# Will this change to a Trainium2 kernel pass its check?

The kernel runs 3 model parts in a row (electra, cnx2, lstm) on the 8 cores of one Trainium2 chip. It is written with Tile and Bass and kept as a source tree under src/, which a build step joins into one file. The check builds it, runs it in the instruction-level simulator with the race detector on, and compares the outputs with a reference. The source before the change passes.

## The change

~~~diff
--- a/src/common/arena.py
+++ b/src/common/arena.py
@@ -21,6 +21,8 @@
             start += nbytes(shape, dtype)
         assert start <= TOTAL, (plan[-1][0], start)
         return start
+    def share(self, name, shape, dtype):
+        self.at[name] = self.nc.dram_tensor(name, list(shape), dtype, addr_space="Shared")
     def __getitem__(self, name):
         return self.at[name]
     def pair_of(self, ap):
--- a/src/common/exchange.py
+++ b/src/common/exchange.py
@@ -10,11 +10,11 @@
         self.sent = Line(env.tc, f"{self.name}_out{len(self.outs) or ''}", env.nc.gpsimd.remote_dma_broadcast_local_sem_inc)
         self.outs.append(self.sent)
         env.transfers.append(self.sent)
-    def send(self, env, dst, src, kind, pattern, **sizes):
+    def send(self, env, dst, src, kind, pattern, shared=False, **sizes):
         if self.renew and self.sent.n:
             self.own(env)
         env.nc.gpsimd.remote_dma_broadcast_einops(dst, src, self.arrived.sem, self.sent.sem, sizes=sizes or None, **{kind: pattern})
-        self.arrived.n += ARRIVED
+        self.arrived.n += ARRIVED * (2 if shared else 1)
         self.sent.n += self.sent.step
         return self.arrived.n
     def close(self, s, dst, src):
--- a/src/common/map.py
+++ b/src/common/map.py
@@ -14,6 +14,7 @@
     work = max(a.stack(bridge, electra.FRONT), a.stack(bridge, electra.BACK), a.stack(state, cnx2.WORK))
     cweights = a.stack(work, cnx2.WEIGHTS)
     assert a.stack(work, lstm.POST) <= cweights
-    end = a.stack(cweights, lstm.RECUR + lstm.STORED)
-    assert end <= TOTAL
+    assert a.stack(cweights, lstm.RECUR) <= TOTAL
+    for t in electra.SHARED + lstm.SHARED:
+        a.share(*t)
 
--- a/src/electra/leave.py
+++ b/src/electra/leave.py
@@ -34,7 +34,7 @@
         i, self.i = self.i, self.i + 1
         a, cols = self.env.arena, slice(128 * i, 128 * i + 128)
         s.need(self.env.nc.gpsimd, "e_y0")
-        self.mail.send(self.env, a["e_y0all"][:, :, cols], a["e_y0"][:, cols], "repeat", "R p f -> S p R f")
+        self.mail.send(self.env, a["e_y0all"][:, :, cols], a["e_y0"][:, cols], "repeat", "R p f -> S p R f", shared=True)
         if i == 3:
             self.mail.close(s, ["e_y0all"], ["e_y0"])
 def store(env):
--- a/src/electra/plan.py
+++ b/src/electra/plan.py
@@ -22,5 +22,6 @@
     ("e_nT", (128, 4, KEEP), BF16), ("e_hid", (128, 16, KEEP), BF16),
 ]
 ROWS = [("e_rows", (1, 6, D), BF16)]
-KEPT = [("e_y0", (KEEP, D), BF16), ("e_y0all", (KEEP, HEADS, D), BF16)]
+KEPT = [("e_y0", (KEEP, D), BF16)]
+SHARED = [("e_y0all", (KEEP, HEADS, D), BF16)]
 
--- a/src/lstm/last.py
+++ b/src/lstm/last.py
@@ -2,12 +2,11 @@
 from concourse.alu_op_type import AluOpType as Op
 from src.common.exchange import Mail
 from src.common.pe import linger, transpose
-from src.lstm.config import SLOTS, UNITS
-from src.lstm.post import HALF, Post
+from src.lstm.config import SLOTS
+from src.lstm.post import Post
 Act = mybir.ActivationFunctionType
-BLOCK = 64
 class Last(Post):
-    banks = {"project": (0, 0), "flip": (0, 1), "up": (0, 0), "turn": ((1, 1), (0, 1), (1, 1)), "down": ((3, 0), (2, 0), (2, 1)), "total": ((3, 1), (0, 0))}
+    banks = {"project": (0, 0), "flip": (0, 1), "up": (0, 0), "turn": ((1, 1), (0, 1), (1, 0)), "down": ((3, 0), (2, 0), (2, 1)), "total": (0, 0)}
     root = "act"
     def __init__(self, *args):
         super().__init__(*args)
@@ -36,6 +35,12 @@
         if end == SLOTS:
             self.note("up", (s.pe, s.pe(mm)))
             s.done(s.pe, s.pe.n, "l_X", "l_wmup")
+    def scale(self):
+        super().scale()
+        a, s, r = self.a, self.s, self.r
+        self.need(self.nc.vector, "scale")
+        m = s.dve(self.nc.vector.tensor_scalar_mul(a["l_diag"][0:r, 0:r], a["ident"][0:r, 0:r], a["l_mv"][0:r, self.ring, 2:3]))
+        self.note("diag", (s.dve, m))
     def finish(self):
         a, nc, s, r, i = self.a, self.nc, self.s, self.r, self.ring
         ps, mv = a.banks[self.banks["up"][0]][0:r, self.banks["up"][1], :], a["l_mv"][0:r, i, :]
@@ -43,38 +48,38 @@
         self.need(nc.vector, "up", "scale")
         self.before("turned", nc.vector, 2)
         self.before("hid_read", nc.scalar, 2)
+        self.before("hid_read", nc.vector, 2)
         for e in (nc.scalar, nc.vector):
             self.before("p_sent", e, 2)
-        s.need(nc.vector, "l_sums")
-        z = []
-        for c in cols:
-            zf = s.dve(nc.vector.scalar_tensor_tensor(out=a["l_zf"][0:r, c], in0=a["l_sums"][0:r, c], scalar=mv[:, 0:1], in1=ps[:, c], op0=Op.mult, op1=Op.add))
-            s.dve.hold(nc.vector, zf)
-            z.append(s.dve(nc.vector.tensor_scalar_mul(a["l_z"][0:r, i, c], a["l_zf"][0:r, c], mv[:, 2:3])))
-        s.give(self.banks["up"], s.dve, zf)
-        hid = [self.hidden(m, cols[m], z[m]) for m in range(2)]
+        s.need(nc.vector, "l_sums", "l_bmup")
+        s.need(nc.scalar, "l_bmup")
+        z = [s.dve(nc.vector.scalar_tensor_tensor(out=a["l_z"][0:r, i, c], in0=a["l_sums"][0:r, c], scalar=mv[:, 0:1], in1=ps[:, c], op0=Op.mult, op1=Op.add)) for c in cols]
+        s.give(self.banks["up"], s.dve, z[2])
+        self.need(nc.tensor, "diag")
+        hid = [self.hidden(m, cols[m], z[m]) for m in range(3)]
         self.env.stream.hold(nc.tensor, "l_wmdown")
         banks = [s.take(bank)[0:r, :] for bank in self.banks["down"]]
         for m in range(3):
-            if m == 1:
-                hid.append(self.hidden(2, cols[2], z[2]))
-            s.act.hold(nc.tensor, hid[m])
-            w = a["l_wmdown"][:, m, :].rearrange("p (s n f) -> p n s f", s=8, n=3)
+            hid[m][0].hold(nc.tensor, hid[m][1])
             for n in range(3):
-                mm = nc.tensor.matmul(banks[n].rearrange("p (s f) -> p s f", s=8), lhsT=a["l_hid"][:, i, m, 0:r], rhs=w[:, n], start=m == 0, stop=m == 2)
+                mm = nc.tensor.matmul(banks[n], lhsT=a["l_hid"][:, i, m, 0:r], rhs=a["l_wmdown"][:, m, 512 * n:512 * n + 512], start=m == 0, stop=m == 2)
                 if m == 2:
                     self.leave(n, banks[n], s.pe(mm))
-        s.done(s.pe, s.pe.n, "l_hid", "l_wmdown", "l_z", "ident")
+        s.done(s.pe, s.pe.n, "l_hid", "l_wmdown", "l_z", "l_diag")
         s.done(s.act, s.act.n, "l_hid", "l_bmup", "l_psend")
-        s.done(s.dve, s.dve.n, "l_z", "l_zf", "l_mv", "l_sums", "l_psend")
+        s.done(s.dve, s.dve.n, "l_z", "l_mv", "l_sums", "l_psend", "l_diag", "l_hid")
     def hidden(self, m, cols, z):
         a, nc, s, r, bank = self.a, self.nc, self.s, self.r, self.banks["turn"][m]
-        ps = s.take(bank)[:, 0:r]
+        ps, out, b = s.take(bank)[:, 0:r], a["l_hid"][:, self.ring, m, 0:r], a["l_bmup"][:, m:m + 1]
         s.dve.hold(nc.tensor, z)
-        s.pe.hold(nc.scalar, s.pe(transpose(self.env, ps, a["l_z"][0:r, self.ring, cols], a["ident"][0:r, 0:r])))
-        s.need(nc.scalar, "l_bmup")
-        h = s.act(nc.scalar.activation(a["l_hid"][:, self.ring, m, 0:r], ps, Act.Relu, bias=a["l_bmup"][:, m:m + 1]))
-        s.give(bank, s.act, h)
+        mark = s.pe(transpose(self.env, ps, a["l_z"][0:r, self.ring, cols], a["l_diag"][0:r, 0:r]))
+        if m == 1:
+            s.pe.hold(nc.vector, mark)
+            h = (s.dve, s.dve(nc.vector.tensor_scalar(out=out, in0=ps, scalar1=b, scalar2=0.0, op0=Op.add, op1=Op.max)))
+        else:
+            s.pe.hold(nc.scalar, mark)
+            h = (s.act, s.act(nc.scalar.activation(out, ps, Act.Relu, bias=b)))
+        s.give(bank, *h)
         return h
     def leave(self, n, ps, mark):
         a, nc, s, r = self.a, self.nc, self.s, self.r
@@ -86,25 +91,5 @@
             s.pe.hold(nc.vector, mark)
             line, m = s.dve, s.dve(nc.vector.tensor_copy(out=out, in_=ps))
         s.give(self.banks["down"][n], line, m)
-        line.hold(nc.gpsimd, m)
-        dst = a["l_precv"][0:r, self.g, :, BLOCK * n:BLOCK * n + BLOCK]
-        self.note("precv", (self.p_mail.arrived, self.p_mail.send(self.env, dst, out, "rearrange", "R p (S f) -> S p R f")))
-    def total(self):
-        a, nc, s, g, r = self.a, self.nc, self.s, self.g, self.r
-        linger(self.env, s, (1, 0), (self.p_mail.sent, self.p_mail.sent.n), 1)
-        self.need(nc.tensor, "precv")
-        self.before("o_sent", nc.vector, 2)
-        for h, bank in enumerate(self.banks["total"]):
-            c = slice(HALF * h, HALF * h + HALF)
-            ps = s.take(bank)[0:r, 0:HALF]
-            self.bias(ps, "l_bmd", c)
-            for k in range(8):
-                mm = nc.tensor.matmul(ps, lhsT=a["ident"][0:r, 0:r], rhs=a["l_precv"][0:r, g, k, c], start=False, stop=k == 7)
-            s.pe.hold(nc.vector, s.pe(mm))
-            m = s.dve(nc.vector.tensor_tensor(out=a["l_own"][0:r, self.ring, c], in0=ps, in1=a["l_xo"][0:r, g, c], op=Op.add))
-            s.dve.hold(nc.gpsimd, m)
-            arrived = self.o_mail.send(self.env, a[f"l_out{g}"][0:r, :, c], a["l_own"][0:r, self.ring, c], "repeat", "R p f -> S p R f")
-        s.done(self.o_mail.arrived, arrived, f"l_out{g}")
-        s.done(s.pe, s.pe.n, "l_precv", "ident", "l_bmd", "ones")
-        s.done(s.dve, s.dve.n, "l_own", "l_xo")
+        self.note(f"part{n}_", (line, m))
 
--- a/src/lstm/layer.py
+++ b/src/lstm/layer.py
@@ -11,11 +11,11 @@
 Act = mybir.ActivationFunctionType
 FILL = {
     0: "rows 0, spin 6", 1: "rows 1, spin 6", 2: "rows 2, columns, spin 6", 3: "spin 8", 4: "0.project, spin 2, 0.flip", 5: "bias, gain 0 12, spin 4",
-    6: "sums 0 12", 7: "0.up 0 12", 8: "0.turn, spin 1, 1.project", 9: "1.flip, 0.down 0 1", 10: "0.down 2, spin 4", 11: "1.up 0 6, 2.project 0, spin 4",
+    6: "sums 0 12", 7: "0.up 0 12", 8: "0.turn, spin 1, 1.project", 9: "1.flip, 0.down 0 1", 10: "0.down 2, spin 4", 11: "1.up 0 6, 2.project 0, spin 3",
 }
 LEE = {1: "y0", 2: "y0", 3: "y0", 4: "y0", 5: "0.share_x", 10: "1.share_x", 11: "0.share_parts"}
-TAIL = """2.project 1, 1.up 6 9, 2.flip, 2.share_x, sqrt, 1.up 9 12, 0.total, 0.share_out, spin 2, 1.turn, 1.down 0, 2.up 0 6, 1.down 1, 2.up 6 12,
-    1.down 2, 1.share_parts, 2.finish, 1.total, 1.share_out, 2.total"""
+TAIL = """2.project 1, 1.up 6 9, 2.flip, 2.share_x, sqrt, 1.up 9 12, 0.total, spin 2, 1.turn, 1.down 0 1, 2.up 0 6, 1.down 2, 1.share_parts,
+    0.share_out, 2.up 6 12, 2.finish, 2.share_parts, 1.total, 1.share_out, 2.total, 2.share_out"""
 RESIDUAL = {1: 0, 2: 1, 7: 2}
 STORES = {6: "e_y0all", 7: "l_y1r"}
 class Stages:
--- a/src/lstm/plan.py
+++ b/src/lstm/plan.py
@@ -19,7 +19,7 @@
     ("l_xres", (128, 2, UNITS), F32), ("l_xo", (128, 3, UNITS), F32),
     ("l_st", (128, 2, 6), F32), ("l_stall", (128, 2, 8, 6), F32), ("l_mv", (128, 2, 8), F32),
     ("l_psend", (128, 2, H), BF16), ("l_precv", (128, 3, 8, UNITS), BF16),
-    ("l_own", (128, 2, UNITS), BF16),
+    ("l_own", (128, 2, UNITS), BF16), ("l_diag", (128, 128), BF16),
 ]
-STORED = [(f"l_out{g}", (128, 8, UNITS), BF16) for g in range(3)]
+SHARED = [(f"l_out{g}", (128, 8, UNITS), BF16) for g in range(3)]
 
--- a/src/lstm/post.py
+++ b/src/lstm/post.py
@@ -204,7 +204,7 @@
     def share_out(self):
         r = self.r
         self.need(self.nc.gpsimd, "own")
-        m = self.o_mail.send(self.env, self.a[f"l_out{self.g}"][0:r, :, :], self.a["l_own"][0:r, self.ring, :], "repeat", "R p f -> S p R f")
+        m = self.o_mail.send(self.env, self.a[f"l_out{self.g}"][0:r, :, :], self.a["l_own"][0:r, self.ring, :], "repeat", "R p f -> S p R f", shared=True)
         self.s.done(self.o_mail.arrived, m, f"l_out{self.g}")
         self.note("o_sent", (self.o_mail.sent, self.o_mail.sent.n))
         self.s.done(self.o_mail.sent, self.o_mail.sent.n, "l_own")
~~~

## Review

The diff rewrites the hunks of src/lstm/last.py and drops its own total and the share of the third group. This look reads lines 1-80 of the file before the change: which tiles, banks, notes and waits did the last group use?

~~~text
$ cat -n src/lstm/last.py | sed -n '1,80p'
1	from concourse import mybir
2	from concourse.alu_op_type import AluOpType as Op
3	from src.common.exchange import Mail
4	from src.common.pe import linger, transpose
5	from src.lstm.config import SLOTS, UNITS
6	from src.lstm.post import HALF, Post
7	Act = mybir.ActivationFunctionType
8	BLOCK = 64
9	class Last(Post):
10	    banks = {"project": (0, 0), "flip": (0, 1), "up": (0, 0), "turn": ((1, 1), (0, 1), (1, 1)), "down": ((3, 0), (2, 0), (2, 1)), "total": ((3, 1), (0, 0))}
11	    root = "act"
12	    def __init__(self, *args):
13	        super().__init__(*args)
14	        self.second = Mail(self.env, "l_x2")
15	    def share_x(self):
16	        a, env, r, i = self.a, self.env, self.r, self.ring
17	        x, xT = self.X(), a["l_xT"][:, i, :, :].rearrange("p h r -> p (h r)")
18	        half = lambda mail, h: mail.send(env, x[:, 6 * h:6 * h + 6, :], xT[:, r * h:r * h + r], "repeat", "R (k q) f -> S (q R) k f", k=6, q=16)
19	        self.need(self.nc.gpsimd, "xT", "st")
20	        half(self.x_mail, 0)
21	        m = self.x_mail.send(env, a["l_stall"][0:r, i, :, :], a["l_st"][0:r, i, :], "repeat", "R p f -> S p R f")
22	        self.note("x", (self.x_mail.arrived, m))
23	        self.note("x_sent", (self.x_mail.sent, self.x_mail.sent.n))
24	        self.note("xb", (self.second.arrived, half(self.second, 1)))
25	    def up(self, first, end):
26	        a, nc, s, bank, x = self.a, self.nc, self.s, self.banks["up"], self.X()
27	        if first == 0:
28	            self.scale()
29	            linger(self.env, s, (1, 0), s.board[f"x_sent{self.g}"][0], 2)
30	        else:
31	            self.need(nc.tensor, "xb")
32	        self.need(nc.tensor, "x")
33	        ps = (s.take(bank) if first == 0 else a.banks[bank[0]][:, bank[1], :])[0:self.r, 0:384]
34	        for k in range(first, end):
35	            mm = nc.tensor.matmul(ps, lhsT=x[:, k, :], rhs=a["l_wmup"][:, k, :], start=k == 0, stop=k == SLOTS - 1)
36	        if end == SLOTS:
37	            self.note("up", (s.pe, s.pe(mm)))
38	            s.done(s.pe, s.pe.n, "l_X", "l_wmup")
39	    def finish(self):
40	        a, nc, s, r, i = self.a, self.nc, self.s, self.r, self.ring
41	        ps, mv = a.banks[self.banks["up"][0]][0:r, self.banks["up"][1], :], a["l_mv"][0:r, i, :]
42	        cols = [slice(128 * m, 128 * m + 128) for m in range(3)]
43	        self.need(nc.vector, "up", "scale")
44	        self.before("turned", nc.vector, 2)
45	        self.before("hid_read", nc.scalar, 2)
46	        for e in (nc.scalar, nc.vector):
47	            self.before("p_sent", e, 2)
48	        s.need(nc.vector, "l_sums")
49	        z = []
50	        for c in cols:
51	            zf = s.dve(nc.vector.scalar_tensor_tensor(out=a["l_zf"][0:r, c], in0=a["l_sums"][0:r, c], scalar=mv[:, 0:1], in1=ps[:, c], op0=Op.mult, op1=Op.add))
52	            s.dve.hold(nc.vector, zf)
53	            z.append(s.dve(nc.vector.tensor_scalar_mul(a["l_z"][0:r, i, c], a["l_zf"][0:r, c], mv[:, 2:3])))
54	        s.give(self.banks["up"], s.dve, zf)
55	        hid = [self.hidden(m, cols[m], z[m]) for m in range(2)]
56	        self.env.stream.hold(nc.tensor, "l_wmdown")
57	        banks = [s.take(bank)[0:r, :] for bank in self.banks["down"]]
58	        for m in range(3):
59	            if m == 1:
60	                hid.append(self.hidden(2, cols[2], z[2]))
61	            s.act.hold(nc.tensor, hid[m])
62	            w = a["l_wmdown"][:, m, :].rearrange("p (s n f) -> p n s f", s=8, n=3)
63	            for n in range(3):
64	                mm = nc.tensor.matmul(banks[n].rearrange("p (s f) -> p s f", s=8), lhsT=a["l_hid"][:, i, m, 0:r], rhs=w[:, n], start=m == 0, stop=m == 2)
65	                if m == 2:
66	                    self.leave(n, banks[n], s.pe(mm))
67	        s.done(s.pe, s.pe.n, "l_hid", "l_wmdown", "l_z", "ident")
68	        s.done(s.act, s.act.n, "l_hid", "l_bmup", "l_psend")
69	        s.done(s.dve, s.dve.n, "l_z", "l_zf", "l_mv", "l_sums", "l_psend")
70	    def hidden(self, m, cols, z):
71	        a, nc, s, r, bank = self.a, self.nc, self.s, self.r, self.banks["turn"][m]
72	        ps = s.take(bank)[:, 0:r]
73	        s.dve.hold(nc.tensor, z)
74	        s.pe.hold(nc.scalar, s.pe(transpose(self.env, ps, a["l_z"][0:r, self.ring, cols], a["ident"][0:r, 0:r])))
75	        s.need(nc.scalar, "l_bmup")
76	        h = s.act(nc.scalar.activation(a["l_hid"][:, self.ring, m, 0:r], ps, Act.Relu, bias=a["l_bmup"][:, m:m + 1]))
77	        s.give(bank, s.act, h)
78	        return h
79	    def leave(self, n, ps, mark):
80	        a, nc, s, r = self.a, self.nc, self.s, self.r
~~~

The old finish scaled z on the vector engine (line 53) and transposed with ident (line 74); line 29 lingers on bank (1, 0), which the diff now gives to turn of group 2. This look reads src/lstm/post.py, named by the import at line 6: how do need, before and the bank tables work?

~~~text
$ cat -n src/lstm/post.py | sed -n '1,80p'
1	from concourse import bass, mybir
2	from concourse.alu_op_type import AluOpType as Op
3	from src.common import norm
4	from src.common.pe import transpose
5	from src.lstm.config import BATCH, EPS, MID, SLOTS, UNITS, weight_slot
6	Act = mybir.ActivationFunctionType
7	HALF = UNITS // 2
8	RINGS = {"project": (3, 1), "flip": (2, 0), "up": (3, 0), "turn": (2, 1), "down": ((3, 0), (2, 0), (2, 1)), "total": (3, 1)}
9	class Post:
10	    banks, root = RINGS, "pool"
11	    def __init__(self, env, s, g, steps, x_mail, p_mail, o_mail):
12	        self.env, self.s, self.g, self.a, self.nc, self.steps = env, s, g, env.arena, env.nc, steps
13	        self.r, self.ring = BATCH * len(steps), g % 2
14	        self.x_mail, self.p_mail, self.o_mail = x_mail, p_mail, o_mail
15	    def note(self, key, *marks):
16	        self.s.note(f"{key}{self.g}", *marks)
17	    def need(self, engine, *keys):
18	        self.s.need(engine, *(f"{key}{self.g}" for key in keys))
19	    def before(self, key, engine, n=1):
20	        if self.g >= n:
21	            self.s.need(engine, f"{key}{self.g - n}")
22	    def residual(self):
23	        a, g, r, row = self.a, self.g, self.r, BATCH * self.steps[0]
24	        rows = slice(row % 128, row % 128 + r)
25	        src = a["l_y1r"][rows, row // 128, bass.ds(self.env.pid["pool"] % 4 * UNITS, UNITS)]
26	        self.s.need(self.nc.gpsimd, f"l_y1r{row // 128}")
27	        self.before("xo_made", self.nc.gpsimd, 2)
28	        if rows.start:
29	            self.s.pool.hold(self.nc.gpsimd, self.s.pool.n)
30	        self.note("xres", (self.s.pool, self.s.pool(self.nc.gpsimd.tensor_copy(out=a["l_xres"][0:r, self.ring, :], in_=src))))
31	        if rows.start:
32	            self.s.pool.hold(self.nc.gpsimd, self.s.pool.n)
33	        self.s.done(self.s.pool, self.s.pool.n, "l_xres")
34	    def bias(self, ps, name, cols=slice(0, UNITS)):
35	        a = self.a
36	        self.env.stream.hold(self.nc.tensor, name)
37	        self.nc.tensor.matmul(ps, lhsT=a["ones"][0:1, 0:ps.shape[0]], rhs=a[name][:, cols], start=True, stop=False)
38	    def keep(self, step):
39	        a, s, k = self.a, self.s, BATCH * self.steps.index(step)
40	        if k == 0:
41	            self.before("kept_read", self.nc.vector)
42	        m = s.dve(self.nc.vector.tensor_copy(out=a["l_tr"][:, :, k:k + BATCH], in_=a["l_hT"][:, step + 1, :].rearrange("p (c b) -> p c b", b=BATCH)))
43	        self.note("kept", (s.dve, m))
44	        s.done(s.dve, m, "l_tr", "l_hT")
45	    def project(self, part=None):
46	        a, nc, s, g, r = self.a, self.nc, self.s, self.g, self.r
47	        bank, xo = self.banks["project"], a["l_xo"][0:r, g, :]
48	        ps = (a.banks[bank[0]][:, bank[1], :] if part else s.take(bank))[:, 0:UNITS]
49	        if part:
50	            out, h = ps[r - BATCH:r, :], lambda c: a["l_hT"][:, self.steps[-1] + 1, BATCH * c:BATCH * c + BATCH]
51	        else:
52	            n = r if part is None else r - BATCH
53	            out, h = ps[0:n, :], lambda c: a["l_tr"][:, c, 0:n]
54	            self.need(nc.tensor, "kept")
55	        self.env.stream.hold(nc.tensor, "l_wo")
56	        self.bias(out, "l_bo")
57	        for c in range(SLOTS):
58	            mm = nc.tensor.matmul(out, lhsT=h(c), rhs=a["l_wo"][:, weight_slot(c), :], start=False, stop=c == SLOTS - 1)
59	        m = s.pe(mm)
60	        self.note("kept_read", (s.pe, m))
61	        if part == 0:
62	            return
63	        s.pe.hold(nc.vector, m)
64	        self.need(nc.vector, "xres")
65	        self.before("flipped", nc.vector, 2)
66	        self.before("x_sent", nc.vector, 2)
67	        x = [s.dve(nc.vector.tensor_tensor(out=out, in0=ps[0:r, :], in1=a["l_xres"][0:r, self.ring, :], op=Op.add)) for out in (a["l_xs"][0:r, self.ring, :], xo)]
68	        s.give(bank, s.dve, x[1])
69	        self.note("xs", (s.dve, x[0]))
70	        self.note("xo_made", (s.dve, x[1]))
71	        s.dve.hold(nc.vector, x[1])
72	        st = s.dve(nc.vector.bn_stats(out=a["l_st"][0:r, self.ring, :], in_=xo))
73	        self.note("st", (s.dve, st))
74	        s.done(s.pe, m, "l_hT", "l_tr", "l_wo", "l_bo", "ones")
75	        s.done(s.dve, st, "l_xres", "l_xo", "l_st", "l_xs")
76	    def flip(self):
77	        a, nc, s, r = self.a, self.nc, self.s, self.r
78	        ps, xs = s.take(self.banks["flip"]), a["l_xs"][0:r, self.ring, :]
79	        self.need(nc.tensor, "xs")
80	        for h in range(2):
~~~

The hunks of the diff also lean on the base class Post further down the same file, where share_parts, total and share_out are likely defined. This look reads the next part of src/lstm/post.py: what does scale mark, and who waits on that mark?

~~~text
$ cat -n src/lstm/post.py | sed -n '81,160p'
81	            mm = transpose(self.env, ps[0:HALF, r * h:r * h + r], xs[:, HALF * h:HALF * h + HALF], a["ident"][0:r, 0:r])
82	        m = s.pe(mm)
83	        self.note("flipped", (s.pe, m))
84	        s.pe.hold(nc.scalar, m)
85	        self.before("x_sent", nc.scalar, 2)
86	        out = a["l_xT"][:, self.ring, :, :].rearrange("p h r -> p (h r)")[:, 0:2 * r]
87	        c = s.act(nc.scalar.activation(out, ps[0:HALF, 0:2 * r], Act.Copy))
88	        s.give(self.banks["flip"], s.act, c)
89	        self.note("xT", (s.act, c))
90	        s.done(s.pe, m, "l_xs", "ident")
91	        s.done(s.act, c, "l_xT")
92	    def X(self):
93	        return self.a["l_X"][:, self.ring, :, :].rearrange("p s r -> p (s r)")[:, 0:SLOTS * self.r].rearrange("p (s r) -> p s r", s=SLOTS)
94	    def share_x(self):
95	        a, env, nc, mail, r, i = self.a, self.env, self.nc, self.x_mail, self.r, self.ring
96	        self.need(nc.gpsimd, "st")
97	        self.need(nc.gpsimd, "xT")
98	        mail.send(env, a["l_stall"][0:r, i, :, :], a["l_st"][0:r, i, :], "repeat", "R p f -> S p R f")
99	        x, xT = self.X(), a["l_xT"][:, i, :, :].rearrange("p h r -> p (h r)")
100	        for h in range(2):
101	            m = mail.send(env, x[:, 6 * h:6 * h + 6, :], xT[:, r * h:r * h + r], "repeat", "R (k q) f -> S (q R) k f", k=6, q=16)
102	        self.note("x", (mail.arrived, m))
103	        self.note("x_sent", (mail.sent, mail.sent.n))
104	        if self.g:
105	            mail.close(self.s, ["l_X", "l_stall"], ["l_xT", "l_st"])
106	    def scale(self):
107	        a, nc, s, r, i = self.a, self.nc, self.s, self.r, self.ring
108	        self.need(nc.vector, "x")
109	        m = norm.row_scale(self.env, s, a["l_stall"][0:r, i, :, :].rearrange("p r f -> p (r f)"), 8, a["l_mv"][0:r, i, :], EPS, root=self.root)
110	        self.note("scale", (s.dve if self.root == "act" else s.pool, m))
111	        s.done(s.dve, s.dve.n, "l_stall", "l_mv")
112	        s.done(s.pool, s.pool.n, "l_mv", "half")
113	        s.done(s.act, s.act.n, "l_mv")
114	    def up(self, first, end):
115	        a, nc, s, r, i, bank, ks = self.a, self.nc, self.s, self.r, self.ring, self.banks["up"], range(first, end)
116	        if first == 0:
117	            self.scale()
118	        ps = (s.take(bank) if ks[0] == 0 else a.banks[bank[0]][:, bank[1], :])[0:r, 0:MID]
119	        self.need(nc.tensor, "x")
120	        s.need(nc.tensor, "l_wmup")
121	        x = self.X()
122	        for k in ks:
123	            mm = nc.tensor.matmul(ps, lhsT=x[:, k, :], rhs=a["l_wmup"][:, k, :], start=k == 0, stop=k == SLOTS - 1)
124	        if ks[-1] != SLOTS - 1:
125	            return
126	        m = s.pe(mm)
127	        s.pe.hold(nc.vector, m)
128	        self.need(nc.vector, "scale")
129	        s.need(nc.vector, "l_sums")
130	        self.before("turned", nc.vector, 2)
131	        z, mv = a["l_zf"][0:r, :], a["l_mv"][0:r, i, :]
132	        m2 = s.dve(nc.vector.scalar_tensor_tensor(out=z, in0=a["l_sums"][0:r, :], scalar=mv[:, 0:1], in1=ps, op0=Op.mult, op1=Op.add))
133	        s.give(self.banks["up"], s.dve, m2)
134	        s.dve.hold(nc.vector, m2)
135	        z = s.dve(nc.vector.tensor_scalar_mul(a["l_z"][0:r, i, :], z, mv[:, 2:3]))
136	        self.note("z", (s.dve, z))
137	        s.done(s.pe, m, "l_X", "l_wmup")
138	        s.done(s.dve, z, "l_z", "l_zf", "l_mv", "l_sums")
139	    def turn(self):
140	        a, nc, s, r, i = self.a, self.nc, self.s, self.r, self.ring
141	        ps = s.take(self.banks["turn"])[:, 0:3 * r].rearrange("p (m r) -> p m r", m=3)
142	        self.need(nc.tensor, "z")
143	        for m in range(3):
144	            mm = transpose(self.env, ps[:, m, :], a["l_z"][0:r, i, 128 * m:128 * m + 128], a["ident"][0:r, 0:r])
145	        mark = s.pe(mm)
146	        self.note("turned", (s.pe, mark))
147	        s.pe.hold(nc.scalar, mark)
148	        s.need(nc.scalar, "l_bmup")
149	        self.before("hid_read", nc.scalar, 2)
150	        for m in range(3):
151	            h = s.act(nc.scalar.activation(a["l_hid"][:, i, m, 0:r], ps[:, m, :], Act.Relu, bias=a["l_bmup"][:, m:m + 1]))
152	            self.note(f"hid{m}_", (s.act, h))
153	        s.give(self.banks["turn"], s.act, h)
154	        s.done(s.pe, mark, "l_z", "ident")
155	        s.done(s.act, h, "l_hid", "l_bmup")
156	    def down(self, *ns):
157	        a, nc, s, r, i = self.a, self.nc, self.s, self.r, self.ring
158	        self.env.stream.hold(nc.tensor, "l_wmdown")
159	        for e in (nc.scalar, nc.vector):
160	            self.before("p_sent", e, 2)
~~~

The diff alters share_out at line 204 of src/lstm/post.py and lets the last group inherit it together with total. This look reads the end of the file: which waits, banks and column order do share_parts, total and share_out use?

~~~text
$ cat -n src/lstm/post.py | sed -n '161,225p'
161	        for n in ns:
162	            bank = self.banks["down"][n]
163	            ps = s.take(bank)[0:r, :]
164	            for m in range(3):
165	                self.need(nc.tensor, f"hid{m}_")
166	                mm = nc.tensor.matmul(ps, lhsT=a["l_hid"][:, i, m, 0:r], rhs=a["l_wmdown"][:, m, 512 * n:512 * n + 512], start=m == 0, stop=m == 2)
167	            m = s.pe(mm)
168	            out = a["l_psend"][0:r, i, 512 * n:512 * n + 512]
169	            if n:
170	                s.pe.hold(nc.scalar, m)
171	                mark = (s.act, s.act(nc.scalar.activation(out, ps, Act.Copy)))
172	            else:
173	                s.pe.hold(nc.vector, m)
174	                mark = (s.dve, s.dve(nc.vector.tensor_copy(out=out, in_=ps)))
175	            self.note(f"part{n}_", mark)
176	            s.give(bank, *mark)
177	        self.note("hid_read", (s.pe, m))
178	        s.done(s.pe, s.pe.n, "l_hid", "l_wmdown")
179	        s.done(s.act, s.act.n, "l_psend")
180	        s.done(s.dve, s.dve.n, "l_psend")
181	    def share_parts(self):
182	        r = self.r
183	        for n in range(3):
184	            self.need(self.nc.gpsimd, f"part{n}_")
185	        m = self.p_mail.send(self.env, self.a["l_precv"][0:r, self.g, :, :], self.a["l_psend"][0:r, self.ring, :], "rearrange", "R p (S f) -> S p R f")
186	        self.note("precv", (self.p_mail.arrived, m))
187	        self.s.done(self.p_mail.arrived, m, "l_precv")
188	        self.note("p_sent", (self.p_mail.sent, self.p_mail.sent.n))
189	        self.s.done(self.p_mail.sent, self.p_mail.sent.n, "l_psend")
190	    def total(self):
191	        a, nc, s, g, r = self.a, self.nc, self.s, self.g, self.r
192	        ps = s.take(self.banks["total"])[0:r, 0:UNITS]
193	        self.bias(ps, "l_bmd")
194	        self.need(nc.tensor, "precv")
195	        for k in range(8):
196	            mm = nc.tensor.matmul(ps, lhsT=a["ident"][0:r, 0:r], rhs=a["l_precv"][0:r, g, k, :], start=False, stop=k == 7)
197	        m = s.pe(mm)
198	        s.pe.hold(nc.vector, m)
199	        self.before("o_sent", nc.vector, 2)
200	        self.note("own", (s.dve, s.dve(nc.vector.tensor_tensor(out=a["l_own"][0:r, self.ring, :], in0=ps, in1=a["l_xo"][0:r, g, :], op=Op.add))))
201	        s.give(self.banks["total"], s.dve, s.dve.n)
202	        s.done(s.pe, m, "l_precv", "ident", "l_bmd", "ones")
203	        s.done(s.dve, s.dve.n, "l_own", "l_xo")
204	    def share_out(self):
205	        r = self.r
206	        self.need(self.nc.gpsimd, "own")
207	        m = self.o_mail.send(self.env, self.a[f"l_out{self.g}"][0:r, :, :], self.a["l_own"][0:r, self.ring, :], "repeat", "R p f -> S p R f")
208	        self.s.done(self.o_mail.arrived, m, f"l_out{self.g}")
209	        self.note("o_sent", (self.o_mail.sent, self.o_mail.sent.n))
210	        self.s.done(self.o_mail.sent, self.o_mail.sent.n, "l_own")
211	    def store(self):
212	        row = BATCH * self.steps[0]
213	        self.nc.sync.dma_start(out=self.env.outs[2][row:row + self.r, :], in_=self.a[f"l_out{self.g}"][0:self.r, :, :].rearrange("p r f -> p (r f)"))
~~~

Lines 106-113 pick the vector engine for the scale mark when root is act; total (line 192) uses one bank and share_out needs own. Whether scale fully orders column 2 of l_mv is not shown there. This look opens row_scale, called at line 109: which engine writes which column, and what mark returns?

~~~text
$ cat -n src/common/norm.py | sed -n '1,50p'
1	from concourse import mybir
2	from concourse.alu_op_type import AluOpType as Op
3	Act = mybir.ActivationFunctionType
4	STAT = 6
5	def row_chunk_stats(env, s, stats, i, x):
6	    return s.dve(env.nc.vector.bn_stats(out=stats[:, STAT * i:STAT * i + STAT], in_=x))
7	def row_scale(env, s, stats, chunks, mv, eps, root="act"):
8	    nc, dve = env.nc, s.dve
9	    dve.hold(nc.vector, dve.n)
10	    m = dve(nc.vector.bn_aggr(out=mv[:, 0:2], in_=stats[:, 0:STAT * chunks]))
11	    if root == "act":
12	        dve.hold(nc.scalar, m)
13	        s.need(nc.scalar, "eps5")
14	        m = s.act(nc.scalar.activation(mv[:, 1:2], mv[:, 1:2], Act.Sqrt, bias=env.eps(eps, mv.shape[0])))
15	        s.act.hold(nc.vector, m)
16	        return dve(nc.vector.reciprocal(mv[:, 2:3], mv[:, 1:2]))
17	    dve.hold(nc.vector, m)
18	    m = dve(nc.vector.tensor_scalar(out=mv[:, 1:2], in0=mv[:, 1:2], scalar1=eps, scalar2=None, op0=Op.add))
19	    dve.hold(nc.gpsimd, m)
20	    s.need(nc.gpsimd, "half")
21	    return s.pool(nc.gpsimd.tensor_tensor(out=mv[:, 2:3], in0=mv[:, 1:2], in1=env.arena["half"][0:mv.shape[0], 0:1], op=Op.pow))
22	def row_normal(env, s, out, x, mv):
23	    return s.dve(env.nc.vector.tensor_scalar(out=out, in0=x, scalar1=mv[:, 0:1], scalar2=mv[:, 2:3], op0=Op.subtract, op1=Op.mult))
~~~

The tail string in the diff sets the order of turn, down, total and share stages, and the last group now takes bank (1, 0), which line 29 of src/lstm/last.py lingers on. This look reads src/lstm/layer.py: how are the stages issued, and where do spin and the stores stand?

~~~text
$ cat -n src/lstm/layer.py | sed -n '1,80p'
1	from concourse import mybir
2	from src.common import tables
3	from src.common.exchange import Mail
4	from src.common.pe import linger, spin
5	from src.electra import leave
6	from src.lstm import prepare, rows
7	from src.lstm.config import STEPS, TILES
8	from src.lstm.last import Last
9	from src.lstm.post import Post
10	from src.lstm.recur import Recurrence
11	Act = mybir.ActivationFunctionType
12	FILL = {
13	    0: "rows 0, spin 6", 1: "rows 1, spin 6", 2: "rows 2, columns, spin 6", 3: "spin 8", 4: "0.project, spin 2, 0.flip", 5: "bias, gain 0 12, spin 4",
14	    6: "sums 0 12", 7: "0.up 0 12", 8: "0.turn, spin 1, 1.project", 9: "1.flip, 0.down 0 1", 10: "0.down 2, spin 4", 11: "1.up 0 6, 2.project 0, spin 4",
15	}
16	LEE = {1: "y0", 2: "y0", 3: "y0", 4: "y0", 5: "0.share_x", 10: "1.share_x", 11: "0.share_parts"}
17	TAIL = """2.project 1, 1.up 6 9, 2.flip, 2.share_x, sqrt, 1.up 9 12, 0.total, 0.share_out, spin 2, 1.turn, 1.down 0, 2.up 0 6, 1.down 1, 2.up 6 12,
18	    1.down 2, 1.share_parts, 2.finish, 1.total, 1.share_out, 2.total"""
19	RESIDUAL = {1: 0, 2: 1, 7: 2}
20	STORES = {6: "e_y0all", 7: "l_y1r"}
21	class Stages:
22	    def __init__(self, env, s, posts, y0):
23	        self.env, self.s, self.posts, self.share = env, s, posts, y0
24	    def __call__(self, names):
25	        for name, *args in (n.split() for n in names.split(",") if n.strip()):
26	            tile, _, what = name.rpartition(".")
27	            getattr(self.posts[int(tile)] if tile else self, what)(*map(int, args))
28	    def spin(self, n):
29	        spin(self.env, self.s, (1, 0), n)
30	    def rows(self, t):
31	        rows.turn(self.env, self.s, t)
32	    def columns(self):
33	        prepare.mlp_columns(self.env, self.s)
34	    def bias(self):
35	        prepare.mlp_bias(self.env, self.s)
36	    def gain(self, a, b):
37	        prepare.mlp_gain(self.env, self.s, range(a, b))
38	    def sums(self, a, b):
39	        prepare.mlp_sums(self.env, self.s, range(a, b), (2, 1))
40	    def sqrt(self):
41	        tables.warm(self.env, self.s, Act.Sqrt)
42	    def y0(self):
43	        self.share.quarter(self.s)
44	def run(env, s, loads):
45	    mails = {n: Mail(env, f"l_{n}") for n in ("x0", "x1", "p0", "p1", "p2", "o0", "o1", "o2")}
46	    posts = [(Last if g == 2 else Post)(env, s, g, steps, mails[f"x{g % 2}"], mails[f"p{g}"], mails[f"o{g}"]) for g, steps in enumerate(TILES)]
47	    rec, y0 = Recurrence(env, s), leave.Share(env)
48	    stages = Stages(env, s, posts, y0)
49	    tables.warm(env, s, Act.Sigmoid)
50	    rows.gather(env, s)
51	    for i in range(STEPS):
52	        step(env, s, rec, posts, i, stages)
53	        env.stream.issue(s, loads[i] if i < len(loads) else [], gate=(s.dve, rec.copied))
54	        if i in STORES:
55	            s.done(s.dve, rec.copied, STORES[i])
56	    rec.close()
57	    rec.mails[(STEPS - 1) % 2].arrived.hold(env.nc.tensor, rec.arrived[STEPS])
58	    stages(TAIL)
59	    s.settle(env.nc.scalar, *(p.o_mail.arrived for p in posts), y0.mail.arrived)
60	    return posts
61	def step(env, s, rec, posts, i, stages):
62	    nc = env.nc
63	    if i == 0:
64	        env.stream.hold(nc.tensor, "l_bin", "l_wback")
65	        s.need(nc.tensor, "l_start", "l_win")
66	        rec.bias(0)
67	        rec.gates_h(0, stop=False)
68	        s.need(nc.tensor, "y1t_first0")
69	        rec.gates_x(0, range(0, 3))
70	        s.need(nc.tensor, "y1t_first1")
71	        rec.ready = s.pe(rec.gates_x(0, range(3, 6), stop=True))
72	        s.need(nc.tensor, "y1t")
73	    else:
74	        rec.gates_h(i)
75	        for e in (nc.vector, nc.gpsimd):
76	            rec.mails[(i - 1) % 2].arrived.hold(e, rec.arrived[i])
77	        next(p for p in posts if i - 1 in p.steps).keep(i - 1)
78	        stages(LEE.get(i, ""))
79	    rec.cell(i)
80	    if i + 1 < STEPS:
~~~

The diff moves e_y0all and l_out to shared DRAM and counts arrivals twice. This look greps src/ for the names around that change: who reads ARRIVED, where do linger, transpose and pair_of stand, and which lines already use shared DRAM?

~~~text
$ grep -rnE 'e_y0all|l_out|ARRIVED|Shared|pair_of|def linger|def transpose|l_zf|l_diag|STORED|KEPT|shared|\.second|LAST\b|Last\(|precv' src
src/electra/layer.py:7:    issue(s, loads.second(env) + small)
src/electra/plan.py:25:KEPT = [("e_y0", (KEEP, D), BF16), ("e_y0all", (KEEP, HEADS, D), BF16)]
src/electra/leave.py:37:        self.mail.send(self.env, a["e_y0all"][:, :, cols], a["e_y0"][:, cols], "repeat", "R p f -> S p R f")
src/electra/leave.py:39:            self.mail.close(s, ["e_y0all"], ["e_y0"])
src/electra/leave.py:42:    al = a["e_y0all"]
src/cnx2/plan.py:17:KEPT = [("c_y1", (128, 2, HK * OWN), BF16), ("y1all", (128, 2, 8, HK * OWN), BF16), ("y1t", (128, KT, POS), BF16)]
src/common/arena.py:26:    def pair_of(self, ap):
src/common/lines.py:18:        whole = [self.env.arena[n][:] if isinstance(n, str) else self.env.arena.pair_of(n) for n in names]
src/common/exchange.py:2:ARRIVED = 16
src/common/exchange.py:6:        self.arrived = Line(env.tc, f"{name}_in", ARRIVED, fresh=True)
src/common/exchange.py:17:        self.arrived.n += ARRIVED
src/common/map.py:10:    kept = a.stack(weights, electra.KEPT + cnx2.MAIL + cnx2.KEPT)
src/common/map.py:17:    end = a.stack(cweights, lstm.RECUR + lstm.STORED)
src/common/pe.py:6:def linger(env, s, bank, sent, n):
src/common/pe.py:9:def transpose(env, out, src, ident):
src/lstm/layer.py:20:STORES = {6: "e_y0all", 7: "l_y1r"}
src/lstm/last.py:9:class Last(Post):
src/lstm/last.py:14:        self.second = Mail(self.env, "l_x2")
src/lstm/last.py:24:        self.note("xb", (self.second.arrived, half(self.second, 1)))
src/lstm/last.py:51:            zf = s.dve(nc.vector.scalar_tensor_tensor(out=a["l_zf"][0:r, c], in0=a["l_sums"][0:r, c], scalar=mv[:, 0:1], in1=ps[:, c], op0=Op.mult, op1=Op.add))
src/lstm/last.py:53:            z.append(s.dve(nc.vector.tensor_scalar_mul(a["l_z"][0:r, i, c], a["l_zf"][0:r, c], mv[:, 2:3])))
src/lstm/last.py:69:        s.done(s.dve, s.dve.n, "l_z", "l_zf", "l_mv", "l_sums", "l_psend")
src/lstm/last.py:90:        dst = a["l_precv"][0:r, self.g, :, BLOCK * n:BLOCK * n + BLOCK]
src/lstm/last.py:91:        self.note("precv", (self.p_mail.arrived, self.p_mail.send(self.env, dst, out, "rearrange", "R p (S f) -> S p R f")))
src/lstm/last.py:95:        self.need(nc.tensor, "precv")
src/lstm/last.py:102:                mm = nc.tensor.matmul(ps, lhsT=a["ident"][0:r, 0:r], rhs=a["l_precv"][0:r, g, k, c], start=False, stop=k == 7)
src/lstm/last.py:106:            arrived = self.o_mail.send(self.env, a[f"l_out{g}"][0:r, :, c], a["l_own"][0:r, self.ring, c], "repeat", "R p f -> S p R f")
src/lstm/last.py:107:        s.done(self.o_mail.arrived, arrived, f"l_out{g}")
src/lstm/last.py:108:        s.done(s.pe, s.pe.n, "l_precv", "ident", "l_bmd", "ones")
src/lstm/plan.py:15:    ("l_staged", (27, 128), BF16), ("l_y1r", (128, 3, 768), BF16), ("l_tr", (128, SLOTS, ROWS), BF16), ("l_X", (128, 2, SLOTS, ROWS), BF16), ("l_z", (128, 2, MID), BF16), ("l_sums", (128, MID), F32), ("l_zf", (128, MID), F32),
src/lstm/plan.py:21:    ("l_psend", (128, 2, H), BF16), ("l_precv", (128, 3, 8, UNITS), BF16),
src/lstm/plan.py:24:STORED = [(f"l_out{g}", (128, 8, UNITS), BF16) for g in range(3)]
src/lstm/post.py:131:        z, mv = a["l_zf"][0:r, :], a["l_mv"][0:r, i, :]
src/lstm/post.py:138:        s.done(s.dve, z, "l_z", "l_zf", "l_mv", "l_sums")
src/lstm/post.py:185:        m = self.p_mail.send(self.env, self.a["l_precv"][0:r, self.g, :, :], self.a["l_psend"][0:r, self.ring, :], "rearrange", "R p (S f) -> S p R f")
src/lstm/post.py:186:        self.note("precv", (self.p_mail.arrived, m))
src/lstm/post.py:187:        self.s.done(self.p_mail.arrived, m, "l_precv")
src/lstm/post.py:194:        self.need(nc.tensor, "precv")
src/lstm/post.py:196:            mm = nc.tensor.matmul(ps, lhsT=a["ident"][0:r, 0:r], rhs=a["l_precv"][0:r, g, k, :], start=False, stop=k == 7)
src/lstm/post.py:202:        s.done(s.pe, m, "l_precv", "ident", "l_bmd", "ones")
(43 lines in all)
~~~

Lines 14-16 of src/common/norm.py hold the reciprocal behind the root and return its mark, so scale covers column 2. Line 55 of src/lstm/layer.py closes e_y0all, which now lives outside the arena. This look searches the docs: what do they say of shared DRAM and broadcasts into them?

~~~text
$ grep -rnE '[Ss]hared|remote_dma_broadcast|is_transpose|permutation' docs
(library or docs, not printed)
~~~

Beside the docs, the library may decide on shared DRAM as well. This look greps lib/concourse for the einops broadcast named at line 16 of src/common/exchange.py: which file and lines treat a Shared destination and its semaphore?

~~~text
$ grep -rnE 'remote_dma_broadcast_einops|"Shared"|is_shared|def remote_dma_broadcast' lib/concourse
(library or docs, not printed)
~~~

The hits in lib/concourse/bass.py, lines 811-830, hand the broadcast to a base class that those lines do not define, and no hit in the docs states the count for a shared destination. This look greps lib/concourse/bass.py: which lines speak of Shared with increments of remote_sem, of pairs, or of a destination written by both cores?

~~~text
$ grep -rnE '(Shared.*(increment|remote_sem|twice|32|pair'"'"'?s? |both|broadcast|`out`))|remote_sem.*(increment|by 16|by 32|rises|twice)|(increment|twice|by 32).*remote_sem' lib/concourse/bass.py
(nothing)
~~~

Last.hidden now passes l_diag, scaled by column 2 of l_mv, to transpose, and its third turn uses bank (1, 0), which spin and linger also use. This look reads src/common/pe.py, imported at line 4 of src/lstm/last.py: is transpose a real product, and does linger take and give its bank?

~~~text
$ cat -n src/common/pe.py | sed -n '1,40p'
1	def spin(env, s, bank, n):
2	    a, ps = env.arena, s.take(bank)
3	    for _ in range(n):
4	        for j in range(4):
5	            env.nc.tensor.matmul(ps[32 * j:32 * j + 32, :], lhsT=a["ones"][:, 0:32], rhs=a["zeros"][:], start=True, stop=True)
6	def linger(env, s, bank, sent, n):
7	    sent[0].hold(env.nc.tensor, sent[1])
8	    spin(env, s, bank, n)
9	def transpose(env, out, src, ident):
10	    return env.nc.tensor.matmul(out, lhsT=src, rhs=ident, start=True, stop=True)
~~~

The grep of lib/concourse/bass.py found nothing on the count. Lines 5 and 9-10 of src/common/pe.py show spin output unread there and transpose as a plain product, so a scaled diagonal is legal. What does the rest of the library say of remote_sem for a Shared destination of the broadcast?

~~~text
$ grep -rnE '(twice|double|32|16|[Ss]hared|pair).{0,80}remote_sem[^a-z_]|remote_sem[^a-z_].{0,80}(twice|doubl|32|16|[Ss]hared|pair)|Shared.{0,60}(twice|32|increments)|(twice|increments).{0,60}Shared' lib/concourse
(library or docs, not printed)
~~~

The last look did not show what a Shared destination adds to remote_sem, so the doubled count and the pair's writes stay open. Closed on read lines: the scale mark, the rings of l_z, l_hid and l_own, the order of columns, and bank (1, 0). Does the check on the changed kernel agree?

## Verdict

1. The change puts e_y0all and l_out in shared DRAM, counts their arrivals double, folds the scale of group 2 into l_diag, and lets Last inherit total and share_out.
2. Diagonal: norm.py 14-16 holds the vector engine behind the root and returns the reciprocal's mark; post.py 110 notes it for root act. The new scale waits on it, and finish waits on diag before the products. pe.py 10 is a plain matmul, so the scaled diagonal gives the scaled transpose; the bias follows. Closed.
3. l_hid now has a vector writer: the added hid_read wait covers it, and hidden returns line and mark for the PE hold. Closed.
4. Bank (1, 0): pe.py 1-8 shows spins written by PE with no reader there; the turn follows on the same engine. Closed.
5. Parts: column order is plain, as in post.py 166, and share_parts, line 185, splits it with one send after the three part marks. total, line 199, waits on o_sent0, noted by the moved 0.share_out. Closed.
6. Queue: gpsimd meets 1.share_parts, 0.share_out, 2.share_parts, each after its producers in the tail. Closed for these.
7. Open: whether a shared destination really raises each semaphore twice, whether the pair's equal writes count as a race, and how the placement of l_diag is ordered with earlier tiles. No line read settles these. The doubling looks deliberate and likely matches the library. This weighs most; likely the kernel passes.

Forecast: passes.

## The check

~~~text
tile_stack_electra_cnx2_lstm.py: 43 modules, 1857 lines
Relative error of output 0 in the simulator: 4.166e-03
Relative error of output 1 in the simulator: 5.172e-03
Relative error of output 2 in the simulator: 6.201e-03
1 passed
~~~

## What the pass rests on

The changed kernel passed, so none of the open points made it fail. Between the reciprocal at line 16 of src/common/norm.py and the diagonal product lies the scale wait of the new scale in src/lstm/last.py. This look reads src/common/lines.py, named in an earlier grep: what does a hold do with the engine and the mark?

~~~text
$ cat -n src/common/lines.py | sed -n '1,70p'
1	from contextlib import contextmanager
2	from src.common.waits import Waits
3	class Line:
4	    def __init__(self, tc, name, step=1, fresh=False):
5	        self.sem, self.step, self.n, self.name = tc.alloc_semaphore(name, fresh=fresh), step, 0, name
6	        self.wait = Waits(self.sem)
7	    def __call__(self, inst):
8	        inst.then_inc(self.sem, self.step)
9	        self.n += self.step
10	        return self.n
11	    def hold(self, engine, mark):
12	        self.wait(engine, mark)
13	class Section:
14	    def __init__(self, env, done):
15	        self.env, self.done_at, self.board, self.credit, self.settled = env, done, {}, {}, set()
16	        self.pe, self.act, self.dve, self.pool = env.lines
17	    def done(self, line, mark, *names):
18	        whole = [self.env.arena[n][:] if isinstance(n, str) else self.env.arena.pair_of(n) for n in names]
19	        self.done_at.setdefault((line.sem, mark), []).extend(whole)
20	    def settle(self, engine, *keep):
21	        last, kept = {}, {line.sem.num for line in (*self.env.lines, *keep)}
22	        for line in self.env.transfers:
23	            if line.n and line.sem.num not in kept:
24	                last[line.sem.num] = (line.sem, line.n)
25	                self.settled.add(line.sem.num)
26	        for sem, mark in self.env.stream.ends():
27	            last[sem.num] = (sem, mark)
28	        for sem, mark in last.values():
29	            engine.wait_ge(sem, mark)
30	        dropped = [self.done_at.pop(key) for key in list(self.done_at) if key[0].num in last]
31	        listed = {t.tensor.name for tensors in self.done_at.values() for t in tensors}
32	        bare = {t.tensor.name: t for tensors in dropped for t in tensors if t.tensor.name not in listed}
33	        self.done_at.setdefault((self.pe.sem, self.pe.n), []).extend(bare.values())
34	    def close_lines(self):
35	        for line in (*self.env.lines, *self.env.transfers):
36	            if line.n and line.sem.num not in self.settled:
37	                self.done_at.setdefault((line.sem, line.n), [])
38	    def note(self, name, *marks):
39	        self.board[name] = marks
40	    def need(self, engine, *names):
41	        for name in names:
42	            for line, mark in self.board[name]:
43	                line.hold(engine, mark)
44	    def meet(self, *engines):
45	        for engine in engines:
46	            for line in self.env.lines:
47	                line.hold(engine, line.n)
48	    def give(self, bank, line, mark):
49	        self.credit[bank] = (line, mark)
50	    def take(self, bank):
51	        if bank in self.credit:
52	            line, mark = self.credit.pop(bank)
53	            line.hold(self.env.nc.tensor, mark)
54	        return self.env.arena.banks[bank[0]][:, bank[1], :]
55	@contextmanager
56	def section(env, name):
57	    done = {}
58	    with env.tc.tile_critical(name=name, done=done):
59	        sec = Section(env, done)
60	        yield sec
61	        sec.close_lines()
~~~

The same wait stands in the new src/lstm/last.py, whose printed text so far is the old one and the diff. This look reads the changed lines: on which line does the scale wait stand, and does any other hold of the vector engine lie between the reciprocal and the product?

~~~text
$ cat -n src/lstm/last.py | sed -n '22,70p'
22	        self.note("x_sent", (self.x_mail.sent, self.x_mail.sent.n))
23	        self.note("xb", (self.second.arrived, half(self.second, 1)))
24	    def up(self, first, end):
25	        a, nc, s, bank, x = self.a, self.nc, self.s, self.banks["up"], self.X()
26	        if first == 0:
27	            self.scale()
28	            linger(self.env, s, (1, 0), s.board[f"x_sent{self.g}"][0], 2)
29	        else:
30	            self.need(nc.tensor, "xb")
31	        self.need(nc.tensor, "x")
32	        ps = (s.take(bank) if first == 0 else a.banks[bank[0]][:, bank[1], :])[0:self.r, 0:384]
33	        for k in range(first, end):
34	            mm = nc.tensor.matmul(ps, lhsT=x[:, k, :], rhs=a["l_wmup"][:, k, :], start=k == 0, stop=k == SLOTS - 1)
35	        if end == SLOTS:
36	            self.note("up", (s.pe, s.pe(mm)))
37	            s.done(s.pe, s.pe.n, "l_X", "l_wmup")
38	    def scale(self):
39	        super().scale()
40	        a, s, r = self.a, self.s, self.r
41	        self.need(self.nc.vector, "scale")
42	        m = s.dve(self.nc.vector.tensor_scalar_mul(a["l_diag"][0:r, 0:r], a["ident"][0:r, 0:r], a["l_mv"][0:r, self.ring, 2:3]))
43	        self.note("diag", (s.dve, m))
44	    def finish(self):
45	        a, nc, s, r, i = self.a, self.nc, self.s, self.r, self.ring
46	        ps, mv = a.banks[self.banks["up"][0]][0:r, self.banks["up"][1], :], a["l_mv"][0:r, i, :]
47	        cols = [slice(128 * m, 128 * m + 128) for m in range(3)]
48	        self.need(nc.vector, "up", "scale")
49	        self.before("turned", nc.vector, 2)
50	        self.before("hid_read", nc.scalar, 2)
51	        self.before("hid_read", nc.vector, 2)
52	        for e in (nc.scalar, nc.vector):
53	            self.before("p_sent", e, 2)
54	        s.need(nc.vector, "l_sums", "l_bmup")
55	        s.need(nc.scalar, "l_bmup")
56	        z = [s.dve(nc.vector.scalar_tensor_tensor(out=a["l_z"][0:r, i, c], in0=a["l_sums"][0:r, c], scalar=mv[:, 0:1], in1=ps[:, c], op0=Op.mult, op1=Op.add)) for c in cols]
57	        s.give(self.banks["up"], s.dve, z[2])
58	        self.need(nc.tensor, "diag")
59	        hid = [self.hidden(m, cols[m], z[m]) for m in range(3)]
60	        self.env.stream.hold(nc.tensor, "l_wmdown")
61	        banks = [s.take(bank)[0:r, :] for bank in self.banks["down"]]
62	        for m in range(3):
63	            hid[m][0].hold(nc.tensor, hid[m][1])
64	            for n in range(3):
65	                mm = nc.tensor.matmul(banks[n], lhsT=a["l_hid"][:, i, m, 0:r], rhs=a["l_wmdown"][:, m, 512 * n:512 * n + 512], start=m == 0, stop=m == 2)
66	                if m == 2:
67	                    self.leave(n, banks[n], s.pe(mm))
68	        s.done(s.pe, s.pe.n, "l_hid", "l_wmdown", "l_z", "l_diag")
69	        s.done(s.act, s.act.n, "l_hid", "l_bmup", "l_psend")
70	        s.done(s.dve, s.dve.n, "l_z", "l_mv", "l_sums", "l_psend", "l_diag", "l_hid")
~~~

Line 12 of src/common/lines.py shows that a hold passes the engine and mark to the wait object. Line 41 of the changed src/lstm/last.py is the hold between the reciprocal and the l_diag product, and no other hold of the vector engine stands between them. Does the check catch its absence?

Line 41 of src/lstm/last.py makes the vector engine wait for the mark that src/common/norm.py returns at line 16 with the reciprocal. That instruction writes column 2 of l_mv, and line 42 reads it as the scalar for l_diag. The wait at line 15 of norm.py covers the root before it, not the reciprocal. Without line 41 the vector engine may read the scale before its write has landed; queue order alone is likely not accepted as an order. The run should end in a data race on l_mv.

~~~diff
--- a/src/lstm/last.py
+++ b/src/lstm/last.py
@@ -38,7 +38,6 @@
     def scale(self):
         super().scale()
         a, s, r = self.a, self.s, self.r
-        self.need(self.nc.vector, "scale")
         m = s.dve(self.nc.vector.tensor_scalar_mul(a["l_diag"][0:r, 0:r], a["ident"][0:r, 0:r], a["l_mv"][0:r, self.ring, 2:3]))
         self.note("diag", (s.dve, m))
     def finish(self):
~~~

The build should succeed and the run should stop in the race detector with a data race (RaceCondition) on l_mv, between the reciprocal of src/common/norm.py line 16 and the tensor_scalar_mul of src/lstm/last.py line 42, both on the vector engine.

~~~text
tile_stack_electra_cnx2_lstm.py: 43 modules, 1856 lines
E   concourse.bass_interp.WorkerRaceCondition: Worker process crashed during simulation: 1 (exit code 1), 2 (exit code 1), 3 (exit code 1), 4 (exit code 1), 5 (exit code 1), 6 (exit code 1), 7 (exit code 1), 8 (exit code 1)
E   Worker 1 raised bass_rust.RaceCondition: Single-core race (core 0)
E   READ(timed_kernel/l_mv_220) without proper synchronization with prior op WRITE(timed_kernel/l_mv_220) which is DVE instruction #244, but this READ is only synchronized with DVE instructions through #243.
E   Prior Instruction I-3615 : DVE Reciprocal wait:S[act]>=142 out=[dt.float32@timed_kernel/l_mv_220_set+2:[[16, 128], [1, 1]]] in=[dt.float32@timed_kernel/l_mv_220_set+1:[[16, 128], [1, 1]]]  update:S[dve]++1 layer=timed_kernel
E   Current Instruction I-3616 : DVE TensorScalarPtr out=[dt.bfloat16@timed_kernel/l_diag_224_set:[[128, 128], [1, 128]]] in=[dt.bfloat16@timed_kernel/ident_96_set:[[128, 128], [1, 128]], dt.float32@timed_kernel/l_mv_220_set+2:[[16, 128], [1, 1]]] op0=AluOpType.mult reverse0=False op1=AluOpType.bypass reverse1=False apply_transpose=False is_tensor_scalar_addr=False is_scalar_tensor_tensor=False is_tensor_tensor_scan=False negate_second_output=False  update:S[dve]++1 layer=timed_kernel
E   Prior WRITE AP: PhysicalAccessPattern(ap=[[16, 128], [1, 1]], offset=2, dtype=dt.float32, dynamic_ap_info=None, memref='timed_kernel/l_mv_220', memsetref='timed_kernel/l_mv_220_set', shape_register=None, bass_ap=None)
E   Current READ AP: PhysicalAccessPattern(ap=[[16, 128], [1, 1]], offset=2, dtype=dt.float32, dynamic_ap_info=None, memref='timed_kernel/l_mv_220', memsetref='timed_kernel/l_mv_220_set', shape_register=None, bass_ap=None)
E   Shadow view of prior WRITE:1757
E   Shadow view of current READ:1757
E   Prior Instruction Traceback:
E     File "test_sim_stack_electra_cnx2_lstm.py", line 1161, in test_tile_stack_electra_cnx2_lstm
E       _rtest()
E     File "test_sim_stack_electra_cnx2_lstm.py", line 867, in test_tile_stack_electra_cnx2_lstm
E       _ret = tile_stack_electra_cnx2_lstm_kernel(tc, ins, outs)
E     File "src/main.py:13, in tile_stack_electra_cnx2_lstm_kernel
E       schedule__run(common_env__Env(tc, ins, outs))
E     File "src/schedule.py:38, in schedule__run
E       posts = lstm_layer__run(env, s, [lstm_loads__mlp_small(env) + wo[0:2], wo[2:5], wo[5:8], up[3:5], up[5:8], md[0:2], md[2:4], md[4:6]])
E     File "src/lstm/layer.py:58, in lstm_layer__run
E       stages(lstm_layer__TAIL)
E     File "src/lstm/layer.py:27, in __call__
E       getattr(self.posts[int(tile)] if tile else self, what)(*map(int, args))
E     File "src/lstm/last.py:27, in up
E       self.scale()
E     File "src/lstm/last.py:39, in scale
E       super().scale()
E     File "src/lstm/post.py:109, in scale
E       m = common_norm__row_scale(self.env, s, a["l_stall"][0:r, i, :, :].rearrange("p r f -> p (r f)"), 8, a["l_mv"][0:r, i, :], lstm_config__EPS, root=self.root)
E     File "src/common/norm.py:16, in common_norm__row_scale
E       return dve(nc.vector.reciprocal(mv[:, 2:3], mv[:, 1:2]))
E   Current Instruction Traceback:
E     File "test_sim_stack_electra_cnx2_lstm.py", line 1161, in test_tile_stack_electra_cnx2_lstm
E       _rtest()
E     File "test_sim_stack_electra_cnx2_lstm.py", line 867, in test_tile_stack_electra_cnx2_lstm
E       _ret = tile_stack_electra_cnx2_lstm_kernel(tc, ins, outs)
E     File "src/main.py:13, in tile_stack_electra_cnx2_lstm_kernel
E       schedule__run(common_env__Env(tc, ins, outs))
E     File "src/schedule.py:38, in schedule__run
E       posts = lstm_layer__run(env, s, [lstm_loads__mlp_small(env) + wo[0:2], wo[2:5], wo[5:8], up[3:5], up[5:8], md[0:2], md[2:4], md[4:6]])
E     File "src/lstm/layer.py:58, in lstm_layer__run
...
E     File "src/lstm/last.py:41, in scale
E       m = s.dve(self.nc.vector.tensor_scalar_mul(a["l_diag"][0:r, 0:r], a["ident"][0:r, 0:r], a["l_mv"][0:r, self.ring, 2:3]))
E   caused by RuntimeError: in instruction I-3616: OpDebugInfo(OpDebugInfoData { op_name: None, tensorizer_id: None, filename: Some("tile_stack_electra_cnx2_lstm.py"), lineno: Some(1510), bass_funcname: Some("lstm_last__Last.scale"), kernel_name: Some("test_tile_stack_electra_cnx2_lstm:timed_kernel"), 
E   (The other workers' errors are in this exception's `raised`, and on stderr.)
1 failed
~~~

## Why

In the changed src/lstm/last.py, Last.scale multiplies ident by column 2 of l_mv into l_diag. The reciprocal at src/common/norm.py line 16 writes that column on the vector engine, and line 41 makes the same engine wait for its mark. With that wait removed, the run ended in RaceCondition on l_mv: the read was synchronized with DVE instructions through #243, and the reciprocal was #244. The two runs isolate this wait alone, not the doubled arrival count, the shared placement of e_y0all and l_out, or the reordered tail. For the last group, the vector engine's read of the reciprocal's result passed behind a wait on the reciprocal's mark, which Last.finish also had before the change, and the read in Last.scale raced once that wait was gone.

Read before the verdict: src/lstm/last.py:1-80, src/lstm/post.py:1-80, src/lstm/post.py:81-160, src/lstm/post.py:161-225, src/common/norm.py:1-50, src/lstm/layer.py:1-80, src/common/pe.py:1-40.
